# Will this change to a Trainium2 kernel pass its check?

The kernel runs 3 model parts in a row (beit, qwen317, starcoder3) on the 8 cores of one Trainium2 chip. It is written with Tile and Bass and kept as a source tree under src/, which a build step joins into one file. The check builds it, runs it in the instruction-level simulator with the race detector on, and compares the outputs with a reference. The source before the change passes.

## The change

~~~diff
--- a/src/beit/ln.py
+++ b/src/beit/ln.py
@@ -1,5 +1,5 @@
 from src.common.arena import narrow16
-from src.common.evac import by_act, by_dve
+from src.common.evac import by_act
 from src.common.stream import landed
 from src.common.types import AF, OP
 def stats(k, m):
@@ -10,7 +10,7 @@
     nc.vector.bn_stats(t.bst[:, m % 2, 1], t.bx[:, m, 512:]).then_inc(s.bs, 1)
     nc.vector.wait_ge(s.bs, m + 1)
     nc.vector.bn_aggr(t.bmv[:, m], t.bst[:, m % 2]).then_inc(s.bm, 1)
-    nc.scalar.wait_ge(s.cd, 5)
+    nc.scalar.wait_ge(s.cd, 6)
     nc.scalar.wait_ge(s.bm, m + 1)
     nc.scalar.activation(rs, t.bmv[:, m, 1:2], AF.Ln, bias=t.eps[:, 0:1], scale=1.0).then_inc(s.br, 1)
     nc.scalar.wait_ge(s.br, 2 * m + 1)
@@ -29,6 +29,5 @@
     for j in range(8):
         last = nc.tensor.transpose(bank[:, j * 128:j * 128 + 128], t.bxn[:, m % 2, j::8], t.ident[:])
     last.then_inc(s.pn, 1)
-    copy = by_act if m % 2 else by_dve
-    copy(k, t.bh0[:, :, m * 128:m * 128 + 128], bank.rearrange("p (j q) -> p j q", j=8), (s.pn, n + 1), s.fn[n % 4])
+    by_act(k, t.bh0[:, :, m * 128:m * 128 + 128], bank.rearrange("p (j q) -> p j q", j=8), (s.pn, n + 1), s.fn[n % 4])
 
--- a/src/beit/qkv.py
+++ b/src/beit/qkv.py
@@ -4,36 +4,35 @@
 from src.common.evac import by_act
 from src.common.matmul import accumulate, flip
 from src.common.stream import landed
-from src.common.types import OP
+from src.common.types import AF, OP
 VEC, VEC2 = 16 * 5, 16 * 17
-ORDER = "T0 T1 B0 Q0 T2 Q1 F0 T3 Q2 F1 T4 Q3 F2 Q4 F3 F4".split()
+ORDER = "S0 S1 X0 B0 T0 S2 X1 T1 Q0 S3 X2 T2 Q1 F0 S4 X3 T3 Q2 F1 X4 T4 Q3 F2 Q4 F3 F4".split()
 def run(k, at):
-    nc, s = k.nc, k.s
-    slot = {(g[0], int(g[1])): at.n + i for i, g in enumerate(ORDER)}
+    nc, s, t = k.nc, k.s, k.t
+    groups = [g for g in ORDER if g[0] in "BTQF"]
+    slot = {(g[0], int(g[1])): at.n + i for i, g in enumerate(groups)}
     nc.vector.wait_ge(s.vec, VEC)
-    nc.vector.tensor_copy(k.t.bvecf[:, :16], k.t.bvec[:, :16]).then_inc(s.cd, 1)
-    ln.stats(k, 0)
-    ln.stats(k, 1)
+    nc.vector.tensor_copy(t.bvecf[:, :16], t.bvec[:, :16]).then_inc(s.cd, 1)
     for g in ORDER:
         kind, m = g[0], int(g[1])
-        n = slot[kind, m]
-        if kind == "T":
+        if kind == "S":
+            ln.stats(k, m)
+        elif kind == "X":
             ln.scale(k, m, slot)
-            ln.turn(k, m, n)
-            if m + 2 < 5:
-                ln.stats(k, m + 2)
+        elif kind == "T":
+            ln.turn(k, m, slot["T", m])
         elif kind == "B":
-            fold_norm(k, n)
+            fold_norm(k, slot["B", 0])
         elif kind == "Q":
-            product(k, m, n, slot["T", m], slot["B", 0])
+            product(k, m, slot["Q", m], slot["T", m], slot["B", 0])
         else:
-            turn_heads(k, m, n, slot["Q", m])
-    return at._replace(n=at.n + len(ORDER)), [slot["F", m] for m in range(5)]
+            turn_heads(k, m, slot["F", m], slot["Q", m])
+    return at._replace(n=at.n + len(groups)), [slot["F", m] for m in range(5)]
 def vectors(k):
     nc, s, t = k.nc, k.s, k.t
     nc.vector.wait_ge(s.vec2, VEC2)
     nc.vector.tensor_copy(t.bvecf[:, 16:], t.bvec[:, 16:]).then_inc(s.cd, 1)
-    nc.vector.wait_ge(s.cd, 8)
+    nc.vector.wait_ge(s.cd, 10)
     nc.vector.tensor_tensor(t.lsbo[:], vec(k, "ls_a"), vec(k, "b_o"), op=OP.mult).then_inc(s.cd, 1)
     nc.vector.tensor_tensor(t.lsbd[:], vec(k, "ls_m"), vec(k, "b_down"), op=OP.mult).then_inc(s.cd, 1)
 def fold_norm(k, n):
@@ -47,15 +46,18 @@
     accumulate(k, bank, lambda j: bias[:, j:j + 1].to_broadcast([128, 128]), lambda j: t.bqkv_w[:, :, j, :], 8, t.bbias[:]).then_inc(s.pn, 1)
     nc.vector.wait_ge(s.pn, n + 1)
     nc.vector.tensor_copy(t.bbiasf[:], bank).then_inc(s.fn[n % 4], 1)
-    nc.vector.wait_ge(s.cd, 6)
-    for j in range(8):
-        last = nc.vector.tensor_scalar(t.bqkv_w[:, :, j, :], t.bqkv_w[:, :, j, :], vec(k, "g_a")[:, j:j + 1], None, op0=OP.mult)
-    last.then_inc(s.cd, 1)
+    for eng, half in ((nc.vector, range(5)), (nc.scalar, range(5, 8))):
+        eng.wait_ge(s.pn, n + 1)
+        eng.wait_ge(s.cd, 7)
+        for j in half:
+            w, g = t.bqkv_w[:, :, j, :], vec(k, "g_a")[:, j:j + 1]
+            last = nc.vector.tensor_scalar(w, w, g, None, op0=OP.mult) if eng is nc.vector else nc.scalar.activation(w, w, AF.Copy, scale=g)
+        last.then_inc(s.cd, 1)
 def product(k, m, n, turned, bias):
     nc, s, t = k.nc, k.s, k.t
     nc.tensor.wait_ge(s.fn[n % 4], n // 4)
     nc.tensor.wait_ge(s.fn[turned % 4], turned // 4 + 1)
-    nc.tensor.wait_ge(s.cd, 7)
+    nc.tensor.wait_ge(s.cd, 9)
     bank = narrow(k, n)[:, :384]
     accumulate(k, bank, lambda j: t.bh0[:, j, m * 128:m * 128 + 128], lambda j: t.bqkv_w[:, :, j, :], 8).then_inc(s.pn, 1)
     nc.vector.wait_ge(s.pn, n + 1)
--- a/src/beit/residual.py
+++ b/src/beit/residual.py
@@ -15,7 +15,7 @@
             last = nc.tensor.matmul(bank[:, :, j], t.bxr[:, j::8], t.ident[:80, a:b], start=True, stop=True)
         last.then_inc(s.pn, 1)
         nc.vector.wait_ge(s.pn, n + 1)
-        nc.vector.wait_ge(s.cd, 9)
+        nc.vector.wait_ge(s.cd, 11)
         nc.vector.tensor_tensor(t.bxt[:, a:b, :], bank, long(t.lsbo[:], b - a), op=OP.add).then_inc(s.fn[n % 4], 1)
     for n in (at.n, at.n + 1):
         nc.vector.wait_ge(s.fn[n % 4], n // 4 + 1)
--- a/src/common/consts.py
+++ b/src/common/consts.py
@@ -3,8 +3,7 @@
 ROWS = stack(
     0, 0, 9, ("ident", [128, 128], BF), ("flip", [128, 128], BF), ("mask", [128, 128], BF), ("sel", [128, 16], BF),
     ("ones", [128, 128], F32), ("one", [1, 128], BF), ("eps", [128, 2], F32),
-)
-END = 1920
+) + stack(13_824, 0, 9, ("zeros", [128, 512], BF))
 def build(k):
     nc, s, t = k.nc, k.s, k.t
     for i, (m, value, pattern, base, op, fill) in enumerate((
@@ -17,6 +16,7 @@
         nc.gpsimd.affine_select(
             out=m[:], in_=m[:], pattern=pattern, base=base, channel_multiplier=1, compare_op=op, fill=fill,
         ).then_inc(s.cp, 1)
+    nc.vector.memset(t.zeros[:], 0.0).then_inc(s.cd, 1)
     nc.vector.memset(t.ones[:], 1.0).then_inc(s.cd, 1)
     nc.vector.memset(t.one[:], 1.0).then_inc(s.cd, 1)
     nc.vector.memset(t.eps[:, 0:1], 1e-6).then_inc(s.cd, 1)
--- /dev/null
+++ b/src/common/warm.py
@@ -0,0 +1,7 @@
+from src.common.arena import narrow
+def warm(k, n, count):
+    nc, s = k.nc, k.s
+    nc.tensor.wait_ge(s.fn[n % 4], n // 4)
+    for _ in range(count):
+        nc.tensor.matmul(narrow(k, n), k.t.ident[:], k.t.zeros[:], start=True, stop=True)
+
--- a/src/qwen317/plan.py
+++ b/src/qwen317/plan.py
@@ -17,17 +17,20 @@
            ("qval", [128, 2, 128], BF), ("qp", [128, 4, 256], BF), ("qpts", [128, 512], BF), ("qmix", [128, 2, 256], BF)),
     *stack(A + 18_432, 5, 5, ("qact", [128, 2, 768], F32), ("qhr", [128, 2, 768], BF), ("qhidt", [128, 2, 768], BF)),
 ]
-def loads(k):
+def loads(k, part, gate=None):
     ins, t = k.ins, k.t
-    for n, a, b in (("q", 0, 256), ("k", 256, 384), ("v", 384, 512)):
+    if part == 0:
+        for n, a, b in (("q", 0, 256), ("k", 256, 384), ("v", 384, 512)):
+            for h in range(2):
+                yield f"qw{n}{h}", t.qqkv_w[:, 8 * h:8 * h + 8, a:b], by_features(ins[f"qwen317_w_{n}"])[:, h], gate
+        yield "qo_w", t.qo_w[:], by_rows(ins["qwen317_w_o"]), gate
+    if part < 2:
+        n = ("gate", "up")[part]
         for h in range(2):
-            yield f"qw{n}{h}", t.qqkv_w[:, 8 * h:8 * h + 8, a:b], by_features(ins[f"qwen317_w_{n}"])[:, h], None
-    yield "qo_w", t.qo_w[:], by_rows(ins["qwen317_w_o"]), None
-    for i, n in enumerate(("gate", "up")):
+            yield f"qw{n}{h}", t.qgu_w[:, part, 8 * h:8 * h + 8, :], by_features(ins[f"qwen317_w_{n}"])[:, h], gate
+    else:
         for h in range(2):
-            yield f"qw{n}{h}", t.qgu_w[:, i, 8 * h:8 * h + 8, :], by_features(ins[f"qwen317_w_{n}"])[:, h], None
-    for h in range(2):
-        yield f"qdown{h}", t.qdown_w[:, 3 * h:3 * h + 3, :], by_rows(ins["qwen317_w_down"])[:, 3 * h:3 * h + 3], None
+            yield f"qdown{h}", t.qdown_w[:, 3 * h:3 * h + 3, :], by_rows(ins["qwen317_w_down"])[:, 3 * h:3 * h + 3], gate
 def small(k, eng):
     ins, t, sem = k.ins, k.t, k.s.vec2
     for i, n in enumerate(("cos", "sin")):
--- a/src/qwen317/qkv.py
+++ b/src/qwen317/qkv.py
@@ -26,7 +26,7 @@
     nc.scalar.wait_ge(s.ra, ra + 2)
     nc.scalar.activation(ms, ms, AF.Exp, scale=-0.5).then_inc(s.ra, 1)
     nc.vector.wait_ge(s.ra, ra + 3)
-    nc.vector.wait_ge(s.cd, 11)
+    nc.vector.wait_ge(s.cd, 13)
     nc.vector.tensor_tensor(v, qk, ms.unsqueeze(2).to_broadcast([128, 3, 128]), op=OP.mult).then_inc(s.fw[w % 2], 1)
     nc.vector.wait_ge(s.fw[w % 2], 2 * (w // 2) + 2)
     nc.vector.tensor_tensor(sw[:, :, :64], v[:, :, 64:], t.qsg[:, m, :, :64], op=OP.mult)
--- a/src/schedule.py
+++ b/src/schedule.py
@@ -3,6 +3,7 @@
 from src.common import arena, consts, exchange, norm, sems, stream, vectors
 from src.common.rows import rows
 from src.common.types import At, BF, F32
+from src.common.warm import warm
 from src.qwen317 import attention as q_attn, mlp as q_mlp, plan as qwen, qkv as q_qkv, tables, tokens as q_tok
 from src.starcoder3 import mlp as s_mlp, plan as star, tokens as s_tok
 def run(tc, ins, outs):
@@ -12,7 +13,6 @@
         t = arena.place(nc, base, consts.ROWS + beit.ROWS + qwen.ROWS + star.ROWS)
         k = SimpleNamespace(tc=tc, nc=nc, ins=ins, outs=outs, s=sems.take(tc), t=t, psum=psum, load={})
         k.y = [nc.dram_tensor(f"y{i}", [n, d], BF) for i, (n, d) in enumerate(((640, 1024), (256, 2048), (128, 3072), (128, 3072)))]
-        k.pid = nc.sync.partition_id()
         tensors = lambda names: [getattr(t, n)[:] for n in names] + [psum[:, :]]
         with tc.tile_critical(name="first", done={(k.s.end[0], 4): tensors(n for n in vars(t) if n not in star.LATE), (k.s.got[8], 16): [k.y[0][:, :]], (k.s.got[17], 16): [k.y[1][:, :]]}):
             at = section(k)
@@ -35,14 +35,19 @@
         nc.scalar.dma_start(t.bbias[:, i * 128:i * 128 + 128], k.ins[f"beit_b_{n}"][:].unsqueeze(0)).then_inc(s.vec, 16)
     norm.table(k)
     consts.build(k)
+    nc.tensor.wait_ge(s.cp, 2)
+    nc.tensor.wait_ge(s.cd, 6)
+    warm(k, 0, 14)
     vectors.load(k, nc.gpsimd, s.vec2, t.bvec[:, 16:], [f"beit_{n}" for n in beit.VECTORS[2:]])
     nc.gpsimd.dma_start(t.brow[:], k.ins["beit_b_up"][:].unsqueeze(0)).then_inc(s.vec2, 16)
     vectors.load(k, nc.gpsimd, s.vec2, t.qvec, qwen.VECTORS)
     qwen.small(k, nc.gpsimd)
     nc.gpsimd.dma_start(t.srow[:], k.ins["starcoder3_b_up"][:].unsqueeze(0)).then_inc(s.vec2, 16)
+    k.pid = nc.sync.partition_id()
     stream.issue(k, beit.loads(k, 1))
-    stream.issue(k, qwen.loads(k))
-    nc.tensor.wait_ge(s.cp, 2)
+    stream.issue(k, qwen.loads(k, 0))
+    stream.issue(k, qwen.loads(k, 1, (s.got[3], 16)))
+    stream.issue(k, qwen.loads(k, 2, (s.got[7], 16)))
 def section(k):
     nc, s, t = k.nc, k.s, k.t
     begin(k)
@@ -54,14 +59,15 @@
     nc.gpsimd.wait_ge(s.credit[0], 16)
     b_attn.ready(k, turned)
     at = b_attn.run(k, at, (3, 4, 0, 1, 2), {3: (0, (3,)), 4: (1, (4,)), 2: (2, (0, 1, 2))})
+    at = b_mlp.enter(k, at, (0, 1), 3, (3, 4))
     tables.build(k)
-    at = b_mlp.enter(k, at, (0, 1), 3, (3, 4))
-    at = b_mlp.enter(k, at, (2,), 4, (0, 1, 2))
+    warm(k, at.n, 20)
     nc.tensor.wait_ge(s.vec2, b_qkv.VEC2)
     made = {}
-    for i, (m, x) in enumerate(((3, 3), (4, 3))):
+    for m in (3, 4):
         made[m] = at.n
-        at = b_mlp.up(k, at, m, x)
+        at = b_mlp.up(k, at, m, 3)
+    at = b_mlp.enter(k, at, (2,), 4, (0, 1, 2))
     at = b_mlp.down(k, at, 3, 0, made[3], [0])
     at = b_mlp.down(k, at, 4, 1, made[4], [1])
     b_mlp.send(k, 5, (3, 4), (at.w - 2, at.w - 1))
@@ -71,23 +77,26 @@
     at = b_mlp.down(k, at, 0, 2, made[0], [2])
     first = at.w - 1
     y_last = t.by[:, 48:, :]
+    norm.table(k)
     at = b_mlp.leave(k, at, 5, (3, 4))
-    norm.table(k)
     at = q_tok.arrive(k, at, 7, y_last)
     made[2] = at.n
     at = b_mlp.up(k, at, 2, 4)
     at = b_mlp.down(k, at, 1, 3, made[1], [2])
     at = b_mlp.down(k, at, 2, 4, made[2], [2])
     b_mlp.send(k, 6, (0, 1, 2), (first, at.w - 2, at.w - 1))
-    stream.issue(k, [g for g in star.loads(k, (s.pw, 2 * at.w), None, None) if g[0] in ("sup0", "sup1")])
+    exchange.grant(k, 1)
+    warm(k, at.n, 12)
+    return qwen_layer(k, at, y_last, (s.pw, 2 * at.w))
+def beit_rest(k, at):
+    nc, s, t = k.nc, k.s, k.t
     at = b_mlp.leave(k, at, 6, (0, 1, 2))
     at = rows(k, at, t.by[:], t.brows[:], (s.nd, at.dve))
     for n in (at.n - 2, at.n - 1):
         nc.gpsimd.wait_ge(s.fn[n % 4], n // 4 + 1)
     exchange.gather_rows(k, 8, k.y[0][:, :].rearrange("(m r p) f -> m r p f", m=5, r=8), t.brows[:])
-    exchange.grant(k, 1)
-    return qwen_layer(k, at, y_last)
-def qwen_layer(k, at, y):
+    return at
+def qwen_layer(k, at, y, beit_done):
     nc, s, t = k.nc, k.s, k.t
     w0 = at.w
     norm.table(k)
@@ -99,7 +108,6 @@
     for m in range(2):
         turned.append(at.n)
         at = q_qkv.rotate(k, at, m, w0 + m)
-    at = q_tok.keep(k, at, y)
     u = at.soft
     at = q_attn.score(k, at, 0, turned)
     at = q_attn.score(k, at, 1, turned)
@@ -107,19 +115,25 @@
     for m in range(2):
         at = q_attn.mix(k, at, m, u + 2 * m)
         q_attn.send(k, 9 + m, m, (at.w - 2, at.w - 1))
-    stream.issue(k, [g for g in star.loads(k, None, (s.pw, 2 * at.w), None) if g[0] in ("sup2", "sdown0")])
-    for m in range(2):
-        at = q_tok.enter(k, at, m, 9 + m, 11 + m, [7])
+    attention_done = (s.pw, 2 * at.w)
+    at = beit_rest(k, at)
+    at = q_tok.keep(k, at, y)
+    warm(k, at.n, 10)
+    at = q_tok.enter(k, at, 0, 9, 11, [7])
+    at = q_tok.enter(k, at, 1, 10, 12, [7])
+    warm(k, at.n, 10)
+    stream.issue(k, star.loads(k, 0, ((s.got[12], 16), beit_done, attention_done)))
     made = []
     for m in range(2):
         at = q_mlp.up(k, at, m, 11 + m)
         made.append(at.w - 1)
-    stream.issue(k, [g for g in star.loads(k, None, None, (s.pw, 2 * at.w)) if g[0] in ("sdown1", "sdown2")])
+    stream.issue(k, star.loads(k, 1, ((s.pw, 2 * at.w),)))
     for m in range(2):
         at = q_mlp.down(k, at, m, made[m], 9 + m)
         q_attn.send(k, 13 + m, m, (at.w - 2, at.w - 1))
     norm.table(k)
     for m in range(2):
+        warm(k, at.n, 6)
         n = at.n
         at = q_tok.leave(k, at, m, 13 + m)
         at = s_tok.arrive(k, at, m, 15 + m, n)
@@ -135,6 +149,7 @@
 def star_layer(k, at):
     nc, s, t = k.nc, k.s, k.t
     w0 = at.w
+    warm(k, at.n, 8)
     for m in range(2):
         at = s_mlp.up(k, at, m, 15 + m)
     for m in range(2):
@@ -142,6 +157,7 @@
         s_mlp.send(k, 18 + m, m, range(at.w - 3, at.w))
     for m in range(2):
         n = at.n
+        warm(k, at.n, 8)
         at = s_tok.leave(k, at, m, 18 + m)
         at = rows(k, at, t.sy[:, 16 * m:16 * m + 16, :], t.srows[:, m, :], (s.fn[n % 4], n // 4 + 1))
         for n in range(at.n - 6, at.n):
--- a/src/starcoder3/plan.py
+++ b/src/starcoder3/plan.py
@@ -13,16 +13,19 @@
     *stack(A + 18_432, 7, 7, ("srows", [16, 2, 3072], BF)),
 ]
 LATE = ("sgot", "spart", "shidt", "srows", "sy", "shr")
-USED = (*LATE, "sx", "shall", "sup0_w", "sup1_w", "sdown0_w", "sdown1_w", "srow", "one", "ident", "sel")
-def loads(k, free_beit, free_attention, free_up):
-    up, down = by_features(k.ins["starcoder3_w_up"]), by_rows(k.ins["starcoder3_w_down"])
-    t = k.t
-    for h in range(2):
-        yield f"sup{h}", t.sup0_w[:, 8 * h:8 * h + 8, :], up[:, h], free_beit
-    yield "sup2", t.sup1_w[:], up[:, 2], free_attention
-    yield "sdown0", t.sdown0_w[:], down[:, 0:2], free_attention
-    for h in range(2):
-        yield f"sdown{h + 1}", t.sdown1_w[:, 2 * h:2 * h + 2, :], down[:, 2 * h + 2:2 * h + 4], free_up
+USED = (*LATE, "sx", "shall", "sup0_w", "sup1_w", "sdown0_w", "sdown1_w", "srow", "one", "ident", "sel", "zeros")
+def loads(k, part, gates):
+    up, down, t = by_features(k.ins["starcoder3_w_up"]), by_rows(k.ins["starcoder3_w_down"]), k.t
+    for gate in gates:
+        k.nc.sync.wait_ge(*gate)
+    if part == 0:
+        for h in range(2):
+            yield f"sup{h}", t.sup0_w[:, 8 * h:8 * h + 8, :], up[:, h], None
+        yield "sup2", t.sup1_w[:], up[:, 2], None
+        yield "sdown0", t.sdown0_w[:], down[:, 0:2], None
+    else:
+        for h in range(2):
+            yield f"sdown{h + 1}", t.sdown1_w[:, 2 * h:2 * h + 2, :], down[:, 2 * h + 2:2 * h + 4], None
 def up_weight(k, j, cols):
     return k.t.sup0_w[:, j, cols] if j < 16 else k.t.sup1_w[:, j - 16, cols]
 def down_weight(k, c, cols):
~~~

## Review

Nothing has been printed beyond the change itself. The change reorders the beit and qwen steps and adds warm matmuls. In which order do the steps of begin and section stand before the change?

~~~text
$ cat -n src/schedule.py | sed -n '1,80p'
1	from types import SimpleNamespace
2	from src.beit import attention as b_attn, mlp as b_mlp, plan as beit, qkv as b_qkv, residual as b_res
3	from src.common import arena, consts, exchange, norm, sems, stream, vectors
4	from src.common.rows import rows
5	from src.common.types import At, BF, F32
6	from src.qwen317 import attention as q_attn, mlp as q_mlp, plan as qwen, qkv as q_qkv, tables, tokens as q_tok
7	from src.starcoder3 import mlp as s_mlp, plan as star, tokens as s_tok
8	def run(tc, ins, outs):
9	    nc = tc.nc
10	    base = -(-nc.sbuf_base // 32) * 32
11	    with nc.sbuf_tensor("arena", [128, arena.SBUF // 2], BF), nc.psum_tensor("psum", [128, 4096], F32) as psum:
12	        t = arena.place(nc, base, consts.ROWS + beit.ROWS + qwen.ROWS + star.ROWS)
13	        k = SimpleNamespace(tc=tc, nc=nc, ins=ins, outs=outs, s=sems.take(tc), t=t, psum=psum, load={})
14	        k.y = [nc.dram_tensor(f"y{i}", [n, d], BF) for i, (n, d) in enumerate(((640, 1024), (256, 2048), (128, 3072), (128, 3072)))]
15	        k.pid = nc.sync.partition_id()
16	        tensors = lambda names: [getattr(t, n)[:] for n in names] + [psum[:, :]]
17	        with tc.tile_critical(name="first", done={(k.s.end[0], 4): tensors(n for n in vars(t) if n not in star.LATE), (k.s.got[8], 16): [k.y[0][:, :]], (k.s.got[17], 16): [k.y[1][:, :]]}):
18	            at = section(k)
19	            finish(k, 0)
20	        nc.sync.dma_start(outs[0][:, :], k.y[0][:, :])
21	        nc.sync.dma_start(outs[1][:, :], k.y[1][:, :])
22	        with tc.tile_critical(name="last", done={(k.s.end[1], 4): tensors(star.USED), (k.s.got[20], 16): [k.y[2][:, :]], (k.s.got[21], 16): [k.y[3][:, :]]}):
23	            star_layer(k, at)
24	            finish(k, 1)
25	        for m in range(2):
26	            nc.sync.dma_start(outs[2][128 * m:128 * m + 128, :], k.y[2 + m][:, :])
27	def finish(k, i):
28	    for eng in (k.nc.tensor, k.nc.scalar, k.nc.vector, k.nc.gpsimd):
29	        eng.drain().then_inc(k.s.end[i], 1)
30	def begin(k):
31	    nc, s, t = k.nc, k.s, k.t
32	    stream.issue(k, beit.loads(k, 0))
33	    vectors.load(k, nc.scalar, s.vec, t.bvec, [f"beit_{n}" for n in beit.VECTORS[:2]])
34	    for i, n in enumerate("qkv"):
35	        nc.scalar.dma_start(t.bbias[:, i * 128:i * 128 + 128], k.ins[f"beit_b_{n}"][:].unsqueeze(0)).then_inc(s.vec, 16)
36	    norm.table(k)
37	    consts.build(k)
38	    vectors.load(k, nc.gpsimd, s.vec2, t.bvec[:, 16:], [f"beit_{n}" for n in beit.VECTORS[2:]])
39	    nc.gpsimd.dma_start(t.brow[:], k.ins["beit_b_up"][:].unsqueeze(0)).then_inc(s.vec2, 16)
40	    vectors.load(k, nc.gpsimd, s.vec2, t.qvec, qwen.VECTORS)
41	    qwen.small(k, nc.gpsimd)
42	    nc.gpsimd.dma_start(t.srow[:], k.ins["starcoder3_b_up"][:].unsqueeze(0)).then_inc(s.vec2, 16)
43	    stream.issue(k, beit.loads(k, 1))
44	    stream.issue(k, qwen.loads(k))
45	    nc.tensor.wait_ge(s.cp, 2)
46	def section(k):
47	    nc, s, t = k.nc, k.s, k.t
48	    begin(k)
49	    at, turned = b_qkv.run(k, At())
50	    b_qkv.vectors(k)
51	    at = b_res.start(k, at)
52	    nc.gpsimd.wait_ge(s.pn, at.n)
53	    exchange.grant(k, 0)
54	    nc.gpsimd.wait_ge(s.credit[0], 16)
55	    b_attn.ready(k, turned)
56	    at = b_attn.run(k, at, (3, 4, 0, 1, 2), {3: (0, (3,)), 4: (1, (4,)), 2: (2, (0, 1, 2))})
57	    tables.build(k)
58	    at = b_mlp.enter(k, at, (0, 1), 3, (3, 4))
59	    at = b_mlp.enter(k, at, (2,), 4, (0, 1, 2))
60	    nc.tensor.wait_ge(s.vec2, b_qkv.VEC2)
61	    made = {}
62	    for i, (m, x) in enumerate(((3, 3), (4, 3))):
63	        made[m] = at.n
64	        at = b_mlp.up(k, at, m, x)
65	    at = b_mlp.down(k, at, 3, 0, made[3], [0])
66	    at = b_mlp.down(k, at, 4, 1, made[4], [1])
67	    b_mlp.send(k, 5, (3, 4), (at.w - 2, at.w - 1))
68	    for m in (0, 1):
69	        made[m] = at.n
70	        at = b_mlp.up(k, at, m, 4)
71	    at = b_mlp.down(k, at, 0, 2, made[0], [2])
72	    first = at.w - 1
73	    y_last = t.by[:, 48:, :]
74	    at = b_mlp.leave(k, at, 5, (3, 4))
75	    norm.table(k)
76	    at = q_tok.arrive(k, at, 7, y_last)
77	    made[2] = at.n
78	    at = b_mlp.up(k, at, 2, 4)
79	    at = b_mlp.down(k, at, 1, 3, made[1], [2])
80	    at = b_mlp.down(k, at, 2, 4, made[2], [2])
~~~

The change edits the second half of src/schedule.py as well. In which order do the remaining steps of section, qwen_layer and star_layer stand before the change, and which waits lie between them?

~~~text
$ cat -n src/schedule.py | sed -n '81,151p'
81	    b_mlp.send(k, 6, (0, 1, 2), (first, at.w - 2, at.w - 1))
82	    stream.issue(k, [g for g in star.loads(k, (s.pw, 2 * at.w), None, None) if g[0] in ("sup0", "sup1")])
83	    at = b_mlp.leave(k, at, 6, (0, 1, 2))
84	    at = rows(k, at, t.by[:], t.brows[:], (s.nd, at.dve))
85	    for n in (at.n - 2, at.n - 1):
86	        nc.gpsimd.wait_ge(s.fn[n % 4], n // 4 + 1)
87	    exchange.gather_rows(k, 8, k.y[0][:, :].rearrange("(m r p) f -> m r p f", m=5, r=8), t.brows[:])
88	    exchange.grant(k, 1)
89	    return qwen_layer(k, at, y_last)
90	def qwen_layer(k, at, y):
91	    nc, s, t = k.nc, k.s, k.t
92	    w0 = at.w
93	    norm.table(k)
94	    for eng in (nc.scalar, nc.vector):
95	        eng.wait_ge(s.sent[6], 16)
96	    at = q_qkv.product(k, at, 0, 7)
97	    at = q_qkv.product(k, at, 1, 7)
98	    turned = []
99	    for m in range(2):
100	        turned.append(at.n)
101	        at = q_qkv.rotate(k, at, m, w0 + m)
102	    at = q_tok.keep(k, at, y)
103	    u = at.soft
104	    at = q_attn.score(k, at, 0, turned)
105	    at = q_attn.score(k, at, 1, turned)
106	    nc.gpsimd.wait_ge(s.credit[1], 16)
107	    for m in range(2):
108	        at = q_attn.mix(k, at, m, u + 2 * m)
109	        q_attn.send(k, 9 + m, m, (at.w - 2, at.w - 1))
110	    stream.issue(k, [g for g in star.loads(k, None, (s.pw, 2 * at.w), None) if g[0] in ("sup2", "sdown0")])
111	    for m in range(2):
112	        at = q_tok.enter(k, at, m, 9 + m, 11 + m, [7])
113	    made = []
114	    for m in range(2):
115	        at = q_mlp.up(k, at, m, 11 + m)
116	        made.append(at.w - 1)
117	    stream.issue(k, [g for g in star.loads(k, None, None, (s.pw, 2 * at.w)) if g[0] in ("sdown1", "sdown2")])
118	    for m in range(2):
119	        at = q_mlp.down(k, at, m, made[m], 9 + m)
120	        q_attn.send(k, 13 + m, m, (at.w - 2, at.w - 1))
121	    norm.table(k)
122	    for m in range(2):
123	        n = at.n
124	        at = q_tok.leave(k, at, m, 13 + m)
125	        at = s_tok.arrive(k, at, m, 15 + m, n)
126	    at = rows(k, at, t.qy[:], t.qrows[:], (s.nd, at.dve))
127	    for n in range(at.n - 4, at.n):
128	        nc.gpsimd.wait_ge(s.fn[n % 4], n // 4 + 1)
129	    exchange.gather_rows(k, 17, k.y[1][:, :].rearrange("(m r p) f -> m r p f", m=2, r=8), t.qrows[:])
130	    for x in range(17):
131	        nc.gpsimd.wait_ge(s.sent[x], 16)
132	    for c in range(2):
133	        nc.gpsimd.wait_ge(s.credit_sent[c], 16)
134	    return at
135	def star_layer(k, at):
136	    nc, s, t = k.nc, k.s, k.t
137	    w0 = at.w
138	    for m in range(2):
139	        at = s_mlp.up(k, at, m, 15 + m)
140	    for m in range(2):
141	        at = s_mlp.down(k, at, m, w0 + m)
142	        s_mlp.send(k, 18 + m, m, range(at.w - 3, at.w))
143	    for m in range(2):
144	        n = at.n
145	        at = s_tok.leave(k, at, m, 18 + m)
146	        at = rows(k, at, t.sy[:, 16 * m:16 * m + 16, :], t.srows[:, m, :], (s.fn[n % 4], n // 4 + 1))
147	        for n in range(at.n - 6, at.n):
148	            nc.gpsimd.wait_ge(s.fn[n % 4], n // 4 + 1)
149	        exchange.gather_rows(k, 20 + m, k.y[2 + m][:, :].rearrange("(m r p) f -> m r p f", m=1, r=8), t.srows[:, m, :])
150	    for x in range(17, 22):
151	        nc.gpsimd.wait_ge(s.sent[x], 16)
~~~

The second half printed: in qwen_layer the keep step stood before score, and leave with channel 6 stood before grant 1 and qwen_layer. Which offsets does the arena give, and how do narrow, narrow16 and wide map a counter onto a PSUM bank?

~~~text
$ cat -n src/common/arena.py | sed -n '1,28p'
1	from types import SimpleNamespace
2	from src.common.types import BF, F32
3	SBUF = 212_640
4	FIXED, BEIT_W, ACTS, QWEN_W = 0, 18_432, 43_008, 113_664
5	def stack(offset, born, dies, *items):
6	    rows = []
7	    for name, shape, dtype in items:
8	        size = 4 if dtype is F32 else 2
9	        for d in shape[1:]:
10	            size *= d
11	        rows.append((name, shape, dtype, offset, -(-size // 32) * 32, born, dies))
12	        offset += -(-size // 32) * 32
13	    return rows
14	def check(rows):
15	    for i, (name, _, _, at, size, born, dies) in enumerate(rows):
16	        assert at + size <= SBUF, (name, at + size)
17	        for other, _, _, at2, size2, born2, dies2 in rows[:i]:
18	            assert name != other and (at + size <= at2 or at2 + size2 <= at or dies < born2 or dies2 < born), (name, other)
19	def place(nc, base, rows):
20	    check(rows)
21	    return SimpleNamespace(**{name: nc.alloc_sbuf_tensor_at(name, shape, dtype, offset=base + at) for name, shape, dtype, at, *_ in rows})
22	def wide(k, w):
23	    return k.psum[:, w % 2 * 1024:w % 2 * 1024 + 1024]
24	def narrow(k, n):
25	    b = 4 + n % 4
26	    return k.psum[:, b * 512:b * 512 + 512]
27	def narrow16(k, n):
28	    return narrow(k, n).bitcast(BF)
~~~

The steps of qwen_layer and star_layer printed in full, so the old order is known. The change raises several s.cd thresholds by one or two. What does consts.build set, how many increments of s.cd does it make, and where do its rows lie?

~~~text
$ cat -n src/common/consts.py | sed -n '1,26p'
1	from src.common.arena import stack
2	from src.common.types import AX, BF, F32, OP
3	ROWS = stack(
4	    0, 0, 9, ("ident", [128, 128], BF), ("flip", [128, 128], BF), ("mask", [128, 128], BF), ("sel", [128, 16], BF),
5	    ("ones", [128, 128], F32), ("one", [1, 128], BF), ("eps", [128, 2], F32),
6	)
7	END = 1920
8	def build(k):
9	    nc, s, t = k.nc, k.s, k.t
10	    for i, (m, value, pattern, base, op, fill) in enumerate((
11	        (t.ident, 1.0, [[-1, 128]], 0, OP.is_equal, 0.0),
12	        (t.flip, 8.0, [[1, 128]], -127, OP.is_equal, 0.0),
13	        (t.mask, 0.0, [[-1, 128]], 0, OP.is_ge, -1e30),
14	    )):
15	        nc.gpsimd.memset(m[:], value).then_inc(s.cp, 1)
16	        nc.gpsimd.wait_ge(s.cp, 2 * i + 1)
17	        nc.gpsimd.affine_select(
18	            out=m[:], in_=m[:], pattern=pattern, base=base, channel_multiplier=1, compare_op=op, fill=fill,
19	        ).then_inc(s.cp, 1)
20	    nc.vector.memset(t.ones[:], 1.0).then_inc(s.cd, 1)
21	    nc.vector.memset(t.one[:], 1.0).then_inc(s.cd, 1)
22	    nc.vector.memset(t.eps[:, 0:1], 1e-6).then_inc(s.cd, 1)
23	    nc.vector.memset(t.eps[:, 1:2], 1e-5).then_inc(s.cd, 1)
24	    nc.vector.wait_ge(s.cp, 2)
25	    with nc.allow_low_precision("each sum is of one 1 and seven 0"):
26	        nc.vector.tensor_reduce(t.sel[:], t.ident[:].rearrange("k (r p) -> k p r", p=16), axis=AX.X, op=OP.add).then_inc(s.cd, 1)
~~~

The change shows that b_qkv.run now takes its order from a longer ORDER list. What do product, turn_heads and fold_norm wait for and increment in src/beit/qkv.py before the change?

~~~text
$ cat -n src/beit/qkv.py | sed -n '1,70p'
1	from src.beit import ln
2	from src.beit.plan import vec
3	from src.common.arena import narrow
4	from src.common.evac import by_act
5	from src.common.matmul import accumulate, flip
6	from src.common.stream import landed
7	from src.common.types import OP
8	VEC, VEC2 = 16 * 5, 16 * 17
9	ORDER = "T0 T1 B0 Q0 T2 Q1 F0 T3 Q2 F1 T4 Q3 F2 Q4 F3 F4".split()
10	def run(k, at):
11	    nc, s = k.nc, k.s
12	    slot = {(g[0], int(g[1])): at.n + i for i, g in enumerate(ORDER)}
13	    nc.vector.wait_ge(s.vec, VEC)
14	    nc.vector.tensor_copy(k.t.bvecf[:, :16], k.t.bvec[:, :16]).then_inc(s.cd, 1)
15	    ln.stats(k, 0)
16	    ln.stats(k, 1)
17	    for g in ORDER:
18	        kind, m = g[0], int(g[1])
19	        n = slot[kind, m]
20	        if kind == "T":
21	            ln.scale(k, m, slot)
22	            ln.turn(k, m, n)
23	            if m + 2 < 5:
24	                ln.stats(k, m + 2)
25	        elif kind == "B":
26	            fold_norm(k, n)
27	        elif kind == "Q":
28	            product(k, m, n, slot["T", m], slot["B", 0])
29	        else:
30	            turn_heads(k, m, n, slot["Q", m])
31	    return at._replace(n=at.n + len(ORDER)), [slot["F", m] for m in range(5)]
32	def vectors(k):
33	    nc, s, t = k.nc, k.s, k.t
34	    nc.vector.wait_ge(s.vec2, VEC2)
35	    nc.vector.tensor_copy(t.bvecf[:, 16:], t.bvec[:, 16:]).then_inc(s.cd, 1)
36	    nc.vector.wait_ge(s.cd, 8)
37	    nc.vector.tensor_tensor(t.lsbo[:], vec(k, "ls_a"), vec(k, "b_o"), op=OP.mult).then_inc(s.cd, 1)
38	    nc.vector.tensor_tensor(t.lsbd[:], vec(k, "ls_m"), vec(k, "b_down"), op=OP.mult).then_inc(s.cd, 1)
39	def fold_norm(k, n):
40	    nc, s, t = k.nc, k.s, k.t
41	    nc.tensor.wait_ge(s.vec, VEC)
42	    for c in "qkv":
43	        nc.tensor.wait_ge(*landed(k, f"bw{c}"))
44	    nc.tensor.wait_ge(s.fn[n % 4], n // 4)
45	    bias = vec(k, "b_a", f32=False)
46	    bank = narrow(k, n)[:, :384]
47	    accumulate(k, bank, lambda j: bias[:, j:j + 1].to_broadcast([128, 128]), lambda j: t.bqkv_w[:, :, j, :], 8, t.bbias[:]).then_inc(s.pn, 1)
48	    nc.vector.wait_ge(s.pn, n + 1)
49	    nc.vector.tensor_copy(t.bbiasf[:], bank).then_inc(s.fn[n % 4], 1)
50	    nc.vector.wait_ge(s.cd, 6)
51	    for j in range(8):
52	        last = nc.vector.tensor_scalar(t.bqkv_w[:, :, j, :], t.bqkv_w[:, :, j, :], vec(k, "g_a")[:, j:j + 1], None, op0=OP.mult)
53	    last.then_inc(s.cd, 1)
54	def product(k, m, n, turned, bias):
55	    nc, s, t = k.nc, k.s, k.t
56	    nc.tensor.wait_ge(s.fn[n % 4], n // 4)
57	    nc.tensor.wait_ge(s.fn[turned % 4], turned // 4 + 1)
58	    nc.tensor.wait_ge(s.cd, 7)
59	    bank = narrow(k, n)[:, :384]
60	    accumulate(k, bank, lambda j: t.bh0[:, j, m * 128:m * 128 + 128], lambda j: t.bqkv_w[:, :, j, :], 8).then_inc(s.pn, 1)
61	    nc.vector.wait_ge(s.pn, n + 1)
62	    nc.vector.wait_ge(s.fn[bias % 4], bias // 4 + 1)
63	    nc.vector.tensor_tensor(t.bqkv[:, m, :], bank, t.bbiasf[:], op=OP.add).then_inc(s.fn[n % 4], 1)
64	def turn_heads(k, m, n, made):
65	    nc, s, t = k.nc, k.s, k.t
66	    nc.tensor.wait_ge(s.fn[made % 4], made // 4 + 1)
67	    flip(k, n, t.bqkv[:, m, :256], 2)
68	    by_act(k, t.bqkt[:, :, m * 128:m * 128 + 128], k_bank(k, n), (s.pn, n + 1), s.fn[n % 4])
69	def k_bank(k, n):
70	    return narrow(k, n)[:, :128].bitcast(k.t.ident.dtype).rearrange("p (i q) -> p i q", i=2)
~~~

The steps printed show loads of qwen and star tiles issued at several points. Where do the qwen tiles lie in the arena, and in which phases are they live?

~~~text
$ cat -n src/qwen317/plan.py | sed -n '1,39p'
1	from src.common import arena
2	from src.common.arena import stack
3	from src.common.stream import by_features, by_rows
4	from src.common.types import BF, F32
5	VECTORS = ("qwen317_g_a", "qwen317_g_m", "starcoder3_g_m", "starcoder3_b_m", "starcoder3_b_down")
6	STARTS = (0, 16, 32, 56, 80, 104)
7	A = arena.ACTS
8	ROWS = [
9	    *stack(4_096, 0, 9, ("qvec", [128, 104], BF), ("qvecf", [128, 104], F32), ("qms", [128, 2, 3], F32), ("qy", [128, 32, 16], BF), ("qrows", [32, 2048], BF)),
10	    *stack(arena.QWEN_W, 0, 4, ("qqkv_w", [128, 16, 512], BF), ("qo_w", [128, 2, 2048], BF)),
11	    *stack(arena.QWEN_W + 24_576, 0, 5, ("qgu_w", [128, 2, 16, 768], BF), ("qdown_w", [128, 6, 2048], BF)),
12	    *stack(A + 62_720, 0, 4, ("qcg", [128, 2, 3, 128], F32), ("qsg", [128, 2, 3, 128], F32), ("qcs", [128, 2, 2, 64], BF), ("qg", [128, 2, 128], BF)),
13	    *stack(A + 42_752, 3, 5, ("qhall", [128, 256, 16], BF)),
14	    *stack(A, 4, 5, ("qgot", [128, 2, 2048], BF), ("qpart", [128, 2, 2048], BF), ("qx", [128, 32, 16], F32)),
15	    *stack(A + 50_944, 3, 5, ("qhs", [128, 32, 16], BF)),
16	    *stack(A + 18_432, 4, 4, ("qn", [128, 2, 3, 128], F32), ("qsw", [128, 2, 3, 128], F32), ("qrot", [128, 2, 384], BF), ("qkt", [128, 3, 256], BF),
17	           ("qval", [128, 2, 128], BF), ("qp", [128, 4, 256], BF), ("qpts", [128, 512], BF), ("qmix", [128, 2, 256], BF)),
18	    *stack(A + 18_432, 5, 5, ("qact", [128, 2, 768], F32), ("qhr", [128, 2, 768], BF), ("qhidt", [128, 2, 768], BF)),
19	]
20	def loads(k):
21	    ins, t = k.ins, k.t
22	    for n, a, b in (("q", 0, 256), ("k", 256, 384), ("v", 384, 512)):
23	        for h in range(2):
24	            yield f"qw{n}{h}", t.qqkv_w[:, 8 * h:8 * h + 8, a:b], by_features(ins[f"qwen317_w_{n}"])[:, h], None
25	    yield "qo_w", t.qo_w[:], by_rows(ins["qwen317_w_o"]), None
26	    for i, n in enumerate(("gate", "up")):
27	        for h in range(2):
28	            yield f"qw{n}{h}", t.qgu_w[:, i, 8 * h:8 * h + 8, :], by_features(ins[f"qwen317_w_{n}"])[:, h], None
29	    for h in range(2):
30	        yield f"qdown{h}", t.qdown_w[:, 3 * h:3 * h + 3, :], by_rows(ins["qwen317_w_down"])[:, 3 * h:3 * h + 3], None
31	def small(k, eng):
32	    ins, t, sem = k.ins, k.t, k.s.vec2
33	    for i, n in enumerate(("cos", "sin")):
34	        eng.dma_start(t.qcs[:, i], ins[f"qwen317_{n}"].rearrange("(m t) d -> t m d", t=128)).then_inc(sem, 16)
35	    for i, n in enumerate(("g_qn", "g_kn")):
36	        eng.dma_start(t.qg[:, i], ins[f"qwen317_{n}"][:].unsqueeze(0).to_broadcast([128, 128])).then_inc(sem, 16)
37	def vec(k, name):
38	    i = VECTORS.index(name)
39	    return k.t.qvecf[:, STARTS[i]:STARTS[i + 1]]
~~~

The steps printed show beit.ROWS placed with the rest, and the change moves beit_rest behind qwen attention. Where do the beit tiles lie, and which of them last into phases of qwen?

~~~text
$ cat -n src/beit/plan.py | sed -n '1,40p'
1	from concourse import bass
2	from src.common import arena
3	from src.common.arena import stack
4	from src.common.stream import by_features, by_rows
5	from src.common.types import BF, F32
6	VECTORS = ("g_a", "b_a", "b_o", "ls_a", "g_m", "b_m", "b_down", "ls_m")
7	ROWS = [
8	    *stack(1_920, 0, 9, ("bvec", [128, 64], BF), ("bvecf", [128, 64], F32), ("lsbo", [128, 8], F32), ("lsbd", [128, 8], F32),
9	           ("mx", [128, 4], F32), ("rs", [128, 4], F32), ("nsum", [128, 48], F32), ("nrstd", [128, 48], F32),
10	           ("bst", [128, 2, 2, 6], F32), ("bmv", [128, 5, 2], F32), ("brs", [128, 5], F32), ("brow", [1, 512], BF)),
11	    *stack(arena.BEIT_W, 0, 3, ("bqkv_w", [128, 3, 8, 128], BF), ("bo_w", [128, 1024], BF), ("bup_w", [128, 8, 512], BF), ("bdown_w", [128, 4, 1024], BF)),
12	    *stack(arena.ACTS, 0, 0, ("bx", [128, 5, 1024], BF), ("bh0", [128, 8, 640], BF), ("bxn", [128, 2, 1024], BF)),
13	    *stack(arena.ACTS, 1, 3, ("bgot", [128, 5, 1024], BF), ("bhall", [128, 640, 8], BF)),
14	    *stack(arena.ACTS + 20_480, 1, 1, ("bpts", [128, 2, 640], BF), ("bmix", [128, 128], BF)),
15	    *stack(arena.ACTS + 24_576, 0, 3, ("bpart", [128, 5, 1024], BF), ("bxt", [128, 80, 8], F32), ("bhs", [128, 80, 8], BF)),
16	    *stack(arena.ACTS + 38_656, 0, 1, ("bqkv", [128, 5, 384], BF), ("bqkt", [128, 2, 640], BF), ("bpos", [128, 2, 1152], BF), ("bp", [128, 2, 2, 640], BF)),
17	    *stack(arena.ACTS + 38_656, 2, 3, ("bhr", [128, 2, 512], BF), ("bhidt", [128, 2, 512], BF)),
18	    *stack(arena.ACTS + 54_784, 0, 0, ("bxr", [80, 1024], BF), ("bbias", [1, 384], BF), ("bbiasf", [128, 384], F32)),
19	    *stack(arena.ACTS + 54_784, 1, 9, ("nx", [128, 512], F32), ("nsq", [128, 512], F32)),
20	    *stack(arena.ACTS + 59_392, 3, 4, ("by", [128, 80, 8], BF), ("brows", [80, 1024], BF)),
21	]
22	def loads(k, part):
23	    ins, t = k.ins, k.t
24	    if part == 0:
25	        for m in range(5):
26	            yield f"bx{m}", t.bx[:, m, :], ins["beit_x"][m * 128:m * 128 + 128, :], None
27	        for i, n in enumerate("qkv"):
28	            yield f"bw{n}", t.bqkv_w[:, i], by_features(ins[f"beit_w_{n}"])[:, 0], None
29	        return
30	    for m in range(5):
31	        yield f"bxr{m}", t.bxr[16 * m:16 * m + 16, :], ins["beit_x"][bass.ds(k.pid * 16 + m * 128, 16), :], None
32	    for e in range(2):
33	        row = ins["beit_pos_bias"][e:e + 1, 0:1152]
34	        yield f"bpos{e}", t.bpos[:, e, :], bass.AP(row.tensor, row.offset, [[1, 128], [1, 1152]]), None
35	    yield "bo_w", t.bo_w[:], ins["beit_w_o"][:, :], None
36	    yield "bup_w", t.bup_w[:], by_features(ins["beit_w_up"])[:, 0], None
37	    yield "bdown_w", t.bdown_w[:], by_rows(ins["beit_w_down"]), None
38	def vec(k, name, f32=True):
39	    i = VECTORS.index(name)
40	    return (k.t.bvecf if f32 else k.t.bvec)[:, 8 * i:8 * i + 8]
~~~

The beit rows answered: bgot starts at ACTS, and qgot starts at A, the same ACTS, while grant 1 moves ahead of leave 6. Hazards: qgot or qpart over unread bgot; s.cd with two incrementers; warm writes to a live bank; bpart under qrot. Which tile does leave in src/beit/mlp.py read, and after which waits?

~~~text
$ cat -n src/beit/mlp.py | sed -n '1,58p'
1	from src.beit import residual
2	from src.beit.plan import vec
3	from src.common import exchange
4	from src.common.arena import narrow, narrow16, wide
5	from src.common.evac import by_act, by_dve
6	from src.common.matmul import accumulate, flip, fold
7	from src.common.norm import layer_norm
8	from src.common.stream import landed
9	from src.common.types import AF
10	def enter(k, at, x_in, x_out, tiles):
11	    nc, s, t, n = k.nc, k.s, k.t, at.n
12	    a, b = 16 * tiles[0], 16 * tiles[-1] + 16
13	    for x in x_in:
14	        nc.tensor.wait_ge(s.got[x], 16)
15	    sums = fold(k, n, [t.bgot[:, m, :] for m in tiles], 8)
16	    at = residual.add(k, at._replace(n=n + 1), n, sums, "ls_a", a, b, t.bxt[:, a:b, :])
17	    at = layer_norm(k, at, t.bxt[:, a:b, :], vec(k, "g_m"), vec(k, "b_m"), 1024, 0, t.bhs[:, a:b, :])
18	    nc.gpsimd.wait_ge(s.nd, at.dve)
19	    exchange.gather(k, x_out, t.bhall[:, 8 * a:8 * b, :].rearrange("p (m r t) c -> p m r (t c)", r=8, t=16),
20	                    t.bhs[:, a:b, :].rearrange("p (m t) c -> p m (t c)", t=16))
21	    return residual.add_bias(k, at, a, b)
22	def up(k, at, m, x):
23	    nc, s, t, n = k.nc, k.s, k.t, at.n
24	    nc.tensor.wait_ge(s.got[x], 16)
25	    nc.tensor.wait_ge(*landed(k, "bup_w"))
26	    nc.tensor.wait_ge(s.fn[n % 4], n // 4)
27	    accumulate(k, narrow(k, n), lambda j: t.bhall[:, m * 128:m * 128 + 128, j], lambda j: t.bup_w[:, j, :], 8, t.brow[:]).then_inc(s.pn, 1)
28	    nc.scalar.wait_ge(s.pn, n + 1)
29	    nc.scalar.activation(t.bhr[:, at.hid % 2, :], narrow(k, n), AF.Gelu_apprx_tanh).then_inc(s.fn[n % 4], 1)
30	    return at._replace(n=n + 1, hid=at.hid + 1)
31	def down(k, at, m, i, made, sent):
32	    nc, s, t, n = k.nc, k.s, k.t, at.n
33	    nc.tensor.wait_ge(s.fn[made % 4], made // 4 + 1)
34	    flip(k, n, t.bhr[:, i % 2, :], 4)
35	    by_dve(k, t.bhidt[:, i % 2, :], narrow16(k, n)[:, :512], (s.pn, n + 1), s.fn[n % 4])
36	    nc.tensor.wait_ge(*landed(k, "bdown_w"))
37	    nc.tensor.wait_ge(s.fn[n % 4], n // 4 + 1)
38	    w = at.w
39	    nc.tensor.wait_ge(s.fw[w % 2], 2 * (w // 2))
40	    for h in range(2):
41	        cols = slice(h * 512, h * 512 + 512)
42	        accumulate(k, wide(k, w)[:, cols], lambda c: t.bhidt[:, i % 2, c * 128:c * 128 + 128], lambda c: t.bdown_w[:, c, cols], 4).then_inc(s.pw, 1)
43	        for x in sent:
44	            (nc.scalar if h else nc.vector).wait_ge(s.sent[x], 16)
45	        (by_act if h else by_dve)(k, t.bpart[:, m, cols], wide(k, w)[:, cols], (s.pw, 2 * w + 1 + h), s.fw[w % 2])
46	    return at._replace(n=n + 1, w=w + 1)
47	def send(k, x, tiles, ends):
48	    nc, s, t = k.nc, k.s, k.t
49	    for w in ends:
50	        nc.gpsimd.wait_ge(s.fw[w % 2], 2 * (w // 2) + 2)
51	    a, b = tiles[0], tiles[-1] + 1
52	    exchange.scatter(k, x, t.bgot[:, a:b, :], t.bpart[:, a:b, :])
53	def leave(k, at, x_in, tiles):
54	    nc, s, t, n = k.nc, k.s, k.t, at.n
55	    a, b = 16 * tiles[0], 16 * tiles[-1] + 16
56	    nc.tensor.wait_ge(s.got[x_in], 16)
57	    sums = fold(k, n, [t.bgot[:, m, :] for m in tiles], 8)
58	    return residual.add(k, at._replace(n=n + 1), n, sums, "ls_m", a, b, t.by[:, a:b, :])
~~~

Leave reads bgot through a fold on tensor after got[x_in], in lines 56 and 57, and send scatters into bgot. The lines show no wait against a later overwrite. Who increments credit in src/common/exchange.py, and what does scatter check before it writes another core's tile?

~~~text
$ cat -n src/common/exchange.py | sed -n '1,11p'
1	def scatter(k, x, out, in_):
2	    return k.nc.gpsimd.remote_dma_broadcast_einops(
3	        out, in_, remote_sem=k.s.got[x], local_sem=k.s.sent[x], rearrange="R (S p) m f -> S (R p) m f", sizes={"p": 16})
4	def gather(k, x, out, in_):
5	    return k.nc.gpsimd.remote_dma_broadcast_einops(
6	        out, in_, remote_sem=k.s.got[x], local_sem=k.s.sent[x], repeat="R p m f -> S p m R f")
7	def gather_rows(k, x, out, in_):
8	    return k.nc.gpsimd.remote_dma_broadcast_einops(
9	        out, in_, remote_sem=k.s.got[x], local_sem=k.s.sent[x], repeat="R (m p) f -> S m R p f", sizes={"p": 16})
10	def grant(k, c):
11	    return k.nc.gpsimd.remote_sem_update_broadcast(remote_sem=k.s.credit[c], local_sem=k.s.credit_sent[c])
~~~

Leave reads bgot in line 57 of src/beit/mlp.py with the wait on got in line 56; the later writer is not yet shown. Which tile does send in src/qwen317/attention.py scatter into, and what do mix and score wait for?

~~~text
$ cat -n src/qwen317/attention.py | sed -n '1,56p'
1	from src.common import exchange
2	from src.common.arena import narrow, narrow16, wide
3	from src.common.evac import by_act, by_dve
4	from src.common.matmul import accumulate, flip
5	from src.common.softmax import peak, weigh
6	from src.common.stream import landed
7	from src.qwen317.config import SCALE
8	def score(k, at, m, turned):
9	    nc, s, t = k.nc, k.s, k.t
10	    n, wd = turned[m], (m + 1) * 128
11	    nc.tensor.wait_ge(s.fn[n % 4], n // 4 + 1)
12	    nc.tensor.wait_ge(s.cp, 6)
13	    for e in range(2):
14	        w = at.w + e
15	        nc.tensor.wait_ge(s.fw[w % 2], 2 * (w // 2))
16	        nc.tensor.matmul(wide(k, w)[:, :wd], t.qkt[:, e, m * 128:wd], t.qkt[:, 2, :wd], start=True, stop=False)
17	        nc.tensor.matmul(wide(k, w)[:, m * 128:wd], t.ident[:], t.mask[:], start=False, stop=True).then_inc(s.pw, 2)
18	    for e in range(2):
19	        peak(k, at.soft + e, at.w + e, wd, SCALE, t.qp[:, 2 * m + e, :wd])
20	    for e in range(2):
21	        weigh(k, at.soft + e, at.w + e, t.qp[:, 2 * m + e, :wd])
22	    return at._replace(w=at.w + 2, soft=at.soft + 2)
23	def mix(k, at, m, u):
24	    nc, s, t, n, b = k.nc, k.s, k.t, at.n, m + 1
25	    bank = narrow16(k, n)
26	    nc.tensor.wait_ge(s.fn[n % 4], n // 4)
27	    nc.tensor.wait_ge(s.sp, u + 2)
28	    for e in range(2):
29	        for r in range(b):
30	            i = (e * b + r) * 128
31	            last = nc.tensor.transpose(bank[:, i:i + 128], t.qp[:, 2 * m + e, r * 128:r * 128 + 128], t.ident[:])
32	    last.then_inc(s.pn, 1)
33	    by_dve(k, t.qpts[:, :256 * b], bank[:, :256 * b], (s.pn, n + 1), s.fn[n % 4])
34	    nc.tensor.wait_ge(s.fn[(n + 1) % 4], (n + 1) // 4)
35	    nc.tensor.wait_ge(s.fn[n % 4], n // 4 + 1)
36	    for e in range(2):
37	        for r in range(b):
38	            i = (e * b + r) * 128
39	            last = nc.tensor.matmul(narrow(k, n + 1)[:, e * 128:e * 128 + 128], t.qval[:, r, :], t.qpts[:, i:i + 128], start=r == 0, stop=r == m)
40	    last.then_inc(s.pn, 1)
41	    by_act(k, t.qmix[:, m, :], narrow(k, n + 1)[:, :256], (s.pn, n + 2), s.fn[(n + 1) % 4])
42	    nc.tensor.wait_ge(*landed(k, "qo_w"))
43	    nc.tensor.wait_ge(s.fn[(n + 1) % 4], (n + 1) // 4 + 1)
44	    for i in range(2):
45	        w = at.w + i
46	        nc.tensor.wait_ge(s.fw[w % 2], 2 * (w // 2))
47	        for h in range(2):
48	            cols, half = slice(1024 * i + 512 * h, 1024 * i + 512 * h + 512), slice(512 * h, 512 * h + 512)
49	            accumulate(k, wide(k, w)[:, half], lambda e: t.qmix[:, m, e * 128:e * 128 + 128], lambda e: t.qo_w[:, e, cols], 2).then_inc(s.pw, 1)
50	            (by_act if h else by_dve)(k, t.qpart[:, m, cols], wide(k, w)[:, half], (s.pw, 2 * w + 1 + h), s.fw[w % 2])
51	    return at._replace(n=n + 2, w=at.w + 2)
52	def send(k, x, m, ends):
53	    nc, s, t = k.nc, k.s, k.t
54	    for w in ends:
55	        nc.gpsimd.wait_ge(s.fw[w % 2], 2 * (w // 2) + 2)
56	    exchange.scatter(k, x, t.qgot[:, m:m + 1, :], t.qpart[:, m:m + 1, :])
~~~

Exchange has no internal guard: scatter in lines 1 to 3 sends at once, and send in src/qwen317/attention.py writes qgot. That leaves the credit wait alone as guard, and bgot 0 to 2 are read by leave 6 later. The fold that reads bgot in leave is so far only named, in src/beit/mlp.py line 57. On which engine does fold in src/common/matmul.py read its tiles, and what does it wait for?

~~~text
$ cat -n src/common/matmul.py | sed -n '1,25p'
1	from src.common.arena import narrow, narrow16
2	def accumulate(k, out, left, right, n, row=None):
3	    nc = k.nc
4	    for j in range(n):
5	        last = nc.tensor.matmul(out, left(j), right(j), start=j == 0, stop=j == n - 1 and row is None)
6	    if row is not None:
7	        last = nc.tensor.matmul(out, k.t.one[:], row, start=False, stop=True)
8	    return last
9	def flip(k, n, rows, count):
10	    nc, s = k.nc, k.s
11	    bank = narrow16(k, n)
12	    nc.tensor.wait_ge(s.fn[n % 4], n // 4)
13	    for i in range(count):
14	        last = nc.tensor.transpose(bank[:, i * 128:i * 128 + 128], rows[:, i * 128:i * 128 + 128], k.t.ident[:])
15	    last.then_inc(s.pn, 1)
16	def fold(k, n, parts, chunks):
17	    nc, s = k.nc, k.s
18	    sums = narrow(k, n)[:, :16 * len(parts) * chunks].rearrange("p (t c) -> p t c", c=chunks)
19	    nc.tensor.wait_ge(s.fn[n % 4], n // 4)
20	    for i, part in enumerate(parts):
21	        for c in range(chunks):
22	            h, j = divmod(c, 8)
23	            last = nc.tensor.matmul(sums[:, 16 * i:16 * i + 16, c], part[:, h * 1024 + j:h * 1024 + 1024:8], k.t.sel[:], start=True, stop=True)
24	    last.then_inc(s.pn, 1)
25	    return sums
~~~

The qwen steps wait on fw, fn and credit. What does the product and rotate code in src/qwen317/qkv.py wait for, and can anything there order the fold of leave 6 before a later send by another core?

~~~text
$ cat -n src/qwen317/qkv.py | sed -n '1,41p'
1	from src.common.arena import narrow16, wide
2	from src.common.evac import by_act
3	from src.common.matmul import accumulate, flip
4	from src.common.stream import landed
5	from src.common.types import AF, AX, OP
6	def product(k, at, m, x):
7	    nc, s, t, w = k.nc, k.s, k.t, at.w
8	    nc.tensor.wait_ge(s.got[x], 16)
9	    for n in "qkv":
10	        for h in range(2):
11	            nc.tensor.wait_ge(*landed(k, f"qw{n}{h}"))
12	    nc.tensor.wait_ge(s.fw[w % 2], 2 * (w // 2))
13	    accumulate(k, wide(k, w)[:, :512], lambda j: t.qhall[:, m * 128:m * 128 + 128, j], lambda j: t.qqkv_w[:, j, :], 16).then_inc(s.pw, 2)
14	    by_act(k, t.qval[:, m, :], wide(k, w)[:, 384:512], (s.pw, 2 * w + 2), s.fw[w % 2])
15	    return at._replace(w=w + 1)
16	def rotate(k, at, m, w):
17	    nc, s, t, n = k.nc, k.s, k.t, at.n
18	    qk = wide(k, w)[:, :384].rearrange("t (h d) -> t h d", h=3)
19	    v, sw, ms, rd, ra = t.qn[:, m], t.qsw[:, m], t.qms[:, m], 4 * m, 3 * m
20	    nc.scalar.wait_ge(s.pw, 2 * w + 2)
21	    nc.scalar.activation(sw, qk, AF.Square).then_inc(s.ra, 1)
22	    nc.vector.wait_ge(s.ra, ra + 1)
23	    nc.vector.tensor_reduce(ms, sw, axis=AX.X, op=OP.add).then_inc(s.rd, 1)
24	    nc.scalar.wait_ge(s.rd, rd + 1)
25	    nc.scalar.activation(ms, ms, AF.Ln, bias=t.eps[:, 0:1], scale=1.0 / 128).then_inc(s.ra, 1)
26	    nc.scalar.wait_ge(s.ra, ra + 2)
27	    nc.scalar.activation(ms, ms, AF.Exp, scale=-0.5).then_inc(s.ra, 1)
28	    nc.vector.wait_ge(s.ra, ra + 3)
29	    nc.vector.wait_ge(s.cd, 11)
30	    nc.vector.tensor_tensor(v, qk, ms.unsqueeze(2).to_broadcast([128, 3, 128]), op=OP.mult).then_inc(s.fw[w % 2], 1)
31	    nc.vector.wait_ge(s.fw[w % 2], 2 * (w // 2) + 2)
32	    nc.vector.tensor_tensor(sw[:, :, :64], v[:, :, 64:], t.qsg[:, m, :, :64], op=OP.mult)
33	    nc.vector.tensor_tensor(sw[:, :, 64:], v[:, :, :64], t.qsg[:, m, :, 64:], op=OP.mult).then_inc(s.rd, 1)
34	    nc.vector.wait_ge(s.rd, rd + 2)
35	    nc.vector.tensor_tensor(v, v, t.qcg[:, m], op=OP.mult).then_inc(s.rd, 1)
36	    nc.vector.wait_ge(s.rd, rd + 3)
37	    nc.vector.tensor_tensor(t.qrot[:, m, :].rearrange("t (h d) -> t h d", h=3), v, sw, op=OP.add).then_inc(s.rd, 1)
38	    nc.tensor.wait_ge(s.rd, rd + 4)
39	    flip(k, n, t.qrot[:, m, :], 3)
40	    by_act(k, t.qkt[:, :, m * 128:m * 128 + 128], narrow16(k, n)[:, :384].rearrange("p (h q) -> p h q", h=3), (s.pn, n + 1), s.fn[n % 4])
41	    return at._replace(n=n + 1)
~~~

The lines of qkv show waits on got[x], weights and fw, none tied to leave 6; fold reads on tensor with s.pn after it, and credit[1] is waited on in line 106 of src/schedule.py. The bytes at ACTS weigh most: grant 1 no longer follows leave 6.

## Verdict

1. The change moves leave 6, rows and gather 8 into beit_rest, behind mix and send 9 and 10, while grant 1 moves up to right after send 6.
2. bgot (src/beit/plan.py line 13) and qgot (src/qwen317/plan.py line 14) both start at ACTS. qgot tile 0 is 2048 × 2 = 4096 bytes, over bgot tiles 0 and 1. The phases 1-3 and 4-5 let arena.check accept this.
3. Before, gpsimd waited for rows after leave 6 (schedule.py lines 83-88), then granted; line 106 held every send into qgot.
4. Now the grant follows send 6 alone, which waits on fw. Another core passes line 106 and scatters into qgot while this core's tensor fold (mlp.py line 57) has not read bgot 0 to 2. scatter has no wait of its own, and the waits of product, score and mix do not follow the fold. This hazard fires.
5. cd: six constants, bvecf 7, the two halves of the fold 8 and 9; the copy in vectors stands on vector behind the Q products, which need 9. The cd hazard is closed. Later waits 10 and 11 fit.
6. qrot over bpart: the waits on sent[6] stay. This hazard is closed.
7. warm waits fn of its bank before writing; closed for the fold lines read.
8. Open: partition_id inside the section, Copy with a scale tile.

Forecast: data race.

## The check

~~~text
tile_stack_beit_qwen317_starcoder3.py: 32 modules, 1137 lines
E   concourse.bass_interp.WorkerRaceCondition: Worker process crashed during simulation: 1 (exit code 1), 2 (exit code 1), 3 (exit code 1), 4 (exit code 1), 5 (exit code 1)
E   Worker 1 raised bass_rust.RaceCondition: Multi-core race on timed_kernel/qgot_155: prior op issued by core 0, current op issued by core 0 (detected on core 0)
E   WRITE(timed_kernel/qgot_155) without proper synchronization with prior op WRITE(timed_kernel/bgot_121) that updates got6 to 2, but this WRITE only waited on got6 >= 0.
E   Prior Instruction I-1381 :  PL RemoteDMABroadcastHostgenTriggerAnt wait:S[fw0]>=16 out=[dt.bfloat16@timed_kernel/bgot_121_set:[[5120, 128], [1, 3072]]] in=[dt.bfloat16@timed_kernel/bpart_125_set:[[5120, 128], [1, 3072]]] contiguous_bytes=6144 remote_sem=147 remote_sem_name=got6 local_sem_update=SyncUpdate(sync_type='semaphore', id=191, ant_name='sent6', update_mode='sem-add-imm', update_value=16, update_reg=None) src_stride_d=4194304 src_stride_i=262144 src_stride_j=0 dst_stride_s=4194304 dst_stride_i=262144 dst_stride_j=0 dim_i=16 dim_j=1 dst_shared=False cce=0 cce_dtype=0 replica_group_size=8 port_peer_only=False  layer=timed_kernel
E   Current Instruction I-1592 :  PL RemoteDMABroadcastHostgenTriggerAnt wait:S[fw0]>=24 out=[dt.bfloat16@timed_kernel/qgot_155_set:[[4096, 128], [1, 2048]]] in=[dt.bfloat16@timed_kernel/qpart_156_set:[[4096, 128], [1, 2048]]] contiguous_bytes=4096 remote_sem=150 remote_sem_name=got9 local_sem_update=SyncUpdate(sync_type='semaphore', id=194, ant_name='sent9', update_mode='sem-add-imm', update_value=16, update_reg=None) src_stride_d=4194304 src_stride_i=262144 src_stride_j=0 dst_stride_s=4194304 dst_stride_i=262144 dst_stride_j=0 dim_i=16 dim_j=1 dst_shared=False cce=0 cce_dtype=0 replica_group_size=8 port_peer_only=False  layer=timed_kernel
E   Prior WRITE AP: PhysicalAccessPattern(ap=[[5120, 16], [1, 3072]], offset=0, dtype=dt.bfloat16, dynamic_ap_info=None, memref='timed_kernel/bgot_121', memsetref='timed_kernel/bgot_121_set', shape_register=None, bass_ap=None)
E   Current WRITE AP: PhysicalAccessPattern(ap=[[4096, 16], [1, 2048]], offset=0, dtype=dt.bfloat16, dynamic_ap_info=None, memref='timed_kernel/qgot_155', memsetref='timed_kernel/qgot_155_set', shape_register=None, bass_ap=None)
E   Shadow view of prior WRITE:465
E   Shadow view of current WRITE:875
E   Prior Instruction Traceback:
E     File "test_sim_stack_beit_qwen317_starcoder3.py", line 1161, in test_tile_stack_beit_qwen317_starcoder3
E       _rtest()
E     File "test_sim_stack_beit_qwen317_starcoder3.py", line 867, in test_tile_stack_beit_qwen317_starcoder3
E       _ret = tile_stack_beit_qwen317_starcoder3_kernel(tc, ins, outs)
E     File "src/main.py:14, in tile_stack_beit_qwen317_starcoder3_kernel
E       schedule__run(tc, ins, outs)
E     File "src/schedule.py:18, in schedule__run
E       at = schedule__section(k)
E     File "src/schedule.py:87, in schedule__section
E       beit_mlp__send(k, 6, (0, 1, 2), (first, at.w - 2, at.w - 1))
E     File "src/beit/mlp.py:52, in beit_mlp__send
E       common_exchange__scatter(k, x, t.bgot[:, a:b, :], t.bpart[:, a:b, :])
E     File "src/common/exchange.py:2, in common_exchange__scatter
E       return k.nc.gpsimd.remote_dma_broadcast_einops(
E     File "concourse/bass.py", line 830, in remote_dma_broadcast_einops
E   Current Instruction Traceback:
E     File "test_sim_stack_beit_qwen317_starcoder3.py", line 1161, in test_tile_stack_beit_qwen317_starcoder3
E       _rtest()
E     File "test_sim_stack_beit_qwen317_starcoder3.py", line 867, in test_tile_stack_beit_qwen317_starcoder3
E       _ret = tile_stack_beit_qwen317_starcoder3_kernel(tc, ins, outs)
E     File "src/main.py:14, in tile_stack_beit_qwen317_starcoder3_kernel
E       schedule__run(tc, ins, outs)
E     File "src/schedule.py:18, in schedule__run
E       at = schedule__section(k)
E     File "src/schedule.py:90, in schedule__section
E       return schedule__qwen_layer(k, at, y_last, (s.pw, 2 * at.w))
E     File "src/schedule.py:117, in schedule__qwen_layer
E       qwen317_attention__send(k, 9 + m, m, (at.w - 2, at.w - 1))
E     File "src/qwen317/attention.py:56, in qwen317_attention__send
...
E     File "concourse/bass.py", line 830, in remote_dma_broadcast_einops
E   caused by RuntimeError: in instruction I-1592: OpDebugInfo(OpDebugInfoData { op_name: None, tensorizer_id: None, filename: Some("tile_stack_beit_qwen317_starcoder3.py"), lineno: Some(172), bass_funcname: Some("common_exchange__scatter"), kernel_name: Some("test_tile_stack_beit_qwen317_starcoder3:timed_kernel"), 
E   (The other workers' errors are in this exception's `raised`, and on stderr.)
1 failed
~~~

## Finding the cause

The check reported a race between the write of send 6 into bgot and the write of send 9 into qgot: the overlap fires, as two writes. Do the other crashed workers in check.log name the same tile, or a second defect?

~~~text
$ grep -rnE 'RaceCondition|without proper sync|Multi-core race|Conflict|waiting for' check.log
33:bass_rust.RaceCondition: Multi-core race on timed_kernel/qgot_155: prior op issued by core 3, current op issued by core 3 (detected on core 3)
103:bass_rust.RaceCondition: Multi-core race on timed_kernel/qgot_155: prior op issued by core 1, current op issued by core 1 (detected on core 1)
173:bass_rust.RaceCondition: Multi-core race on timed_kernel/qgot_155: prior op issued by core 2, current op issued by core 2 (detected on core 2)
243:bass_rust.RaceCondition: Multi-core race on timed_kernel/qgot_155: prior op issued by core 0, current op issued by core 0 (detected on core 0)
313:bass_rust.RaceCondition: Multi-core race on timed_kernel/qgot_155: prior op issued by core 4, current op issued by core 4 (detected on core 4)
379:E   concourse.bass_interp.WorkerRaceCondition: Worker process crashed during simulation: 1 (exit code 1), 2 (exit code 1), 3 (exit code 1), 4 (exit code 1), 5 (exit code 1)
380:E   Worker 1 raised bass_rust.RaceCondition: Multi-core race on timed_kernel/qgot_155: prior op issued by core 0, current op issued by core 0 (detected on core 0)
381:E   WRITE(timed_kernel/qgot_155) without proper synchronization with prior op WRITE(timed_kernel/bgot_121) that updates got6 to 2, but this WRITE only waited on got6 >= 0.
~~~

The cure is to let the fold of leave 6 run before the grant. Which lines stand now in section, beit_rest and qwen_layer of src/schedule.py, from send 6 to send 10?

~~~text
$ cat -n src/schedule.py | sed -n '80,126p'
80	    norm.table(k)
81	    at = b_mlp.leave(k, at, 5, (3, 4))
82	    at = q_tok.arrive(k, at, 7, y_last)
83	    made[2] = at.n
84	    at = b_mlp.up(k, at, 2, 4)
85	    at = b_mlp.down(k, at, 1, 3, made[1], [2])
86	    at = b_mlp.down(k, at, 2, 4, made[2], [2])
87	    b_mlp.send(k, 6, (0, 1, 2), (first, at.w - 2, at.w - 1))
88	    exchange.grant(k, 1)
89	    warm(k, at.n, 12)
90	    return qwen_layer(k, at, y_last, (s.pw, 2 * at.w))
91	def beit_rest(k, at):
92	    nc, s, t = k.nc, k.s, k.t
93	    at = b_mlp.leave(k, at, 6, (0, 1, 2))
94	    at = rows(k, at, t.by[:], t.brows[:], (s.nd, at.dve))
95	    for n in (at.n - 2, at.n - 1):
96	        nc.gpsimd.wait_ge(s.fn[n % 4], n // 4 + 1)
97	    exchange.gather_rows(k, 8, k.y[0][:, :].rearrange("(m r p) f -> m r p f", m=5, r=8), t.brows[:])
98	    return at
99	def qwen_layer(k, at, y, beit_done):
100	    nc, s, t = k.nc, k.s, k.t
101	    w0 = at.w
102	    norm.table(k)
103	    for eng in (nc.scalar, nc.vector):
104	        eng.wait_ge(s.sent[6], 16)
105	    at = q_qkv.product(k, at, 0, 7)
106	    at = q_qkv.product(k, at, 1, 7)
107	    turned = []
108	    for m in range(2):
109	        turned.append(at.n)
110	        at = q_qkv.rotate(k, at, m, w0 + m)
111	    u = at.soft
112	    at = q_attn.score(k, at, 0, turned)
113	    at = q_attn.score(k, at, 1, turned)
114	    nc.gpsimd.wait_ge(s.credit[1], 16)
115	    for m in range(2):
116	        at = q_attn.mix(k, at, m, u + 2 * m)
117	        q_attn.send(k, 9 + m, m, (at.w - 2, at.w - 1))
118	    attention_done = (s.pw, 2 * at.w)
119	    at = beit_rest(k, at)
120	    at = q_tok.keep(k, at, y)
121	    warm(k, at.n, 10)
122	    at = q_tok.enter(k, at, 0, 9, 11, [7])
123	    at = q_tok.enter(k, at, 1, 10, 12, [7])
124	    warm(k, at.n, 10)
125	    stream.issue(k, star.loads(k, 0, ((s.got[12], 16), beit_done, attention_done)))
126	    made = []
~~~

When leave 6 moves ahead of mix, rows in src/common/rows.py keeps its place. Which waits does rows make, and does it use the counter n?

~~~text
$ cat -n src/common/rows.py | sed -n '1,14p'
1	from src.common.arena import narrow
2	from src.common.evac import by_act, by_dve
3	def rows(k, at, y, out, ready):
4	    nc, s = k.nc, k.s
5	    _, t, c = y.shape
6	    nc.tensor.wait_ge(*ready)
7	    for i in range(c // 4):
8	        n, h, half = at.n + i, i // 2, i % 2
9	        nc.tensor.wait_ge(s.fn[n % 4], n // 4)
10	        for j in range(8):
11	            last = nc.tensor.matmul(narrow(k, n)[:t, j::8], y[:, :, h * 8 + j], k.t.ident[:, 64 * half:64 * half + 64], start=True, stop=True)
12	        last.then_inc(s.pn, 1)
13	        (by_act if i % 2 else by_dve)(k, out[:, i * 512:i * 512 + 512], narrow(k, n)[:t, :], (s.pn, n + 1), s.fn[n % 4])
14	    return at._replace(n=at.n + c // 4)
~~~

Score leaves softmax work on vector and scalar before leave 6 would run. Do peak and weigh in src/common/softmax.py touch nx, nd or narrow banks?

~~~text
$ cat -n src/common/softmax.py | sed -n '1,19p'
1	from src.common.arena import wide
2	from src.common.types import AF, AX, OP
3	def peak(k, u, w, width, scale, p):
4	    nc, s = k.nc, k.s
5	    scores = wide(k, w)[:, :width]
6	    mx, rs = k.t.mx[:, u % 4:u % 4 + 1], k.t.rs[:, u % 4:u % 4 + 1]
7	    nc.vector.wait_ge(s.pw, 2 * w + 2)
8	    nc.vector.reduce_max(mx, scores, axis=AX.X).then_inc(s.sx, 1)
9	    nc.vector.wait_ge(s.sx, 2 * u + 1)
10	    nc.vector.tensor_scalar(mx, mx, -scale, None, op0=OP.mult).then_inc(s.sx, 1)
11	    nc.scalar.wait_ge(s.sx, 2 * u + 2)
12	    nc.scalar.activation(p, scores, AF.Exp, bias=mx, scale=scale, accum_out=rs).then_inc(s.fw[w % 2], 2)
13	def weigh(k, u, w, p):
14	    nc, s = k.nc, k.s
15	    rs = k.t.rs[:, u % 4:u % 4 + 1]
16	    nc.vector.wait_ge(s.fw[w % 2], 2 * (w // 2) + 2)
17	    nc.vector.reciprocal(rs, rs).then_inc(s.sr, 1)
18	    nc.vector.wait_ge(s.sr, u + 1)
19	    nc.vector.tensor_scalar(p, p, rs, None, op0=OP.mult).then_inc(s.sp, 1)
~~~

The five crashed workers each report a race on qgot; no second defect shows in the listing. rows and softmax touch neither bgot nor credit. Leave 6 can stand after score, where its fold waits on got6, and the grant can follow its s.pn. Does that order pass the check?

The message names the scatter of channel 9 into qgot, which waited on got6 >= 0, after the scatter of channel 6 into bgot. Both tiles start at ACTS. Channel 9 is held by credit[1] (schedule.py line 114). The change put grant 1 directly after send 6 (line 88) and moved leave 6, whose tensor wait on got[6] and fold of bgot stood before the grant, into beit_rest (line 93), behind both mix and send steps. So a core grants credit while channel 6 has neither landed nor been read. The cure puts leave 6 after both score steps and lets gpsimd wait for the s.pn of its fold before it grants; rows, gather 8 and keep stay behind send 10, where the change put them.

~~~diff
--- a/src/schedule.py
+++ b/src/schedule.py
@@ -85,12 +85,10 @@
     at = b_mlp.down(k, at, 1, 3, made[1], [2])
     at = b_mlp.down(k, at, 2, 4, made[2], [2])
     b_mlp.send(k, 6, (0, 1, 2), (first, at.w - 2, at.w - 1))
-    exchange.grant(k, 1)
     warm(k, at.n, 12)
     return qwen_layer(k, at, y_last, (s.pw, 2 * at.w))
 def beit_rest(k, at):
     nc, s, t = k.nc, k.s, k.t
-    at = b_mlp.leave(k, at, 6, (0, 1, 2))
     at = rows(k, at, t.by[:], t.brows[:], (s.nd, at.dve))
     for n in (at.n - 2, at.n - 1):
         nc.gpsimd.wait_ge(s.fn[n % 4], n // 4 + 1)
@@ -111,6 +109,9 @@
     u = at.soft
     at = q_attn.score(k, at, 0, turned)
     at = q_attn.score(k, at, 1, turned)
+    at = b_mlp.leave(k, at, 6, (0, 1, 2))
+    nc.gpsimd.wait_ge(s.pn, at.n)
+    exchange.grant(k, 1)
     nc.gpsimd.wait_ge(s.credit[1], 16)
     for m in range(2):
         at = q_attn.mix(k, at, m, u + 2 * m)
~~~

The kernel likely passes: every send into qgot then waits for credit that each core gives after its fold of bgot, and that fold waits on got6. The wait cannot block, since send 6 stands before it on gpsimd. A second race elsewhere in the moved steps is the remaining risk.

~~~text
tile_stack_beit_qwen317_starcoder3.py: 32 modules, 1138 lines
Relative error of output 0 in the simulator: 3.371e-03
Relative error of output 1 in the simulator: 4.711e-03
Relative error of output 2 in the simulator: 5.296e-03
1 passed
~~~

The fix was run again with one part left out at a time (lines of the changed kernel):
- src/schedule.py:88: needed; without it: E   concourse.bass_interp.WorkerRaceCondition: Worker process crashed during simulation: 1 (exit code 1), 2 (exit code 1), 3 (exit code 1), 4 (exit code 1), 5 (exit code 1), 6 (exit code 1), 7 (exit c
- src/schedule.py:93: needed; without it: E   concourse.bass_interp.WorkerRaceCondition: Worker process crashed during simulation: 1 (exit code 1), 2 (exit code 1), 3 (exit code 1), 4 (exit code 1), 5 (exit code 1)
- src/schedule.py:114: needed; without it: E   concourse.bass_interp.WorkerFailure: Worker process crashed during simulation: 1 (exit code 1), 2 (exit code 1), 3 (exit code 1), 4 (exit code 1), 5 (exit code 1), 6 (exit code 1), 7 (exit code 1)

## Why

In src/beit/plan.py and src/qwen317/plan.py, bgot and qgot both start at ACTS. The change put grant 1 in src/schedule.py right after send 6 and moved leave 6, whose tensor wait on got[6] precedes its fold of bgot, behind send 10. Credit[1] could then admit send 9 into qgot while nothing made channel 6 arrive first. Worker 1's RaceCondition names those two writes and got6 >= 0; a conflict with the fold's read is not isolated. With leave 6 and a gpsimd wait for its fold's s.pn before the grant, the check passed; with the early grant also kept, a WorkerRaceCondition came back.

For these two tiles sharing bytes, the grant for the later one failed ahead of the earlier one's arrival wait and fold, and held behind them, before the change and in the fix.

Read before the verdict: src/schedule.py:1-80, src/schedule.py:81-151, src/common/arena.py:1-28, src/common/consts.py:1-26, src/beit/qkv.py:1-70, src/qwen317/plan.py:1-39, src/beit/plan.py:1-40, src/beit/mlp.py:1-58, src/common/exchange.py:1-11, src/qwen317/attention.py:1-56, src/common/matmul.py:1-25, src/qwen317/qkv.py:1-41.
